# Will this change to a Trainium2 kernel pass its check?

The kernel runs 3 model parts in a row (vith, minicpm2, bitnet) on the 8 cores of one Trainium2 chip. It is written with Tile and Bass and kept as a source tree under src/, which a build step joins into one file. The check builds it, runs it in the instruction-level simulator with the race detector on, and compares the outputs with a reference. The source before the change passes.

## The change

~~~diff
--- a/src/common/exchange.py
+++ b/src/common/exchange.py
@@ -10,6 +10,11 @@
 def _move(k, out, calls, how):
     got = next(k.slots)
     n = sum(k.cc.remote_dma_broadcast_einops(dst, src, remote_sem=got, **{how: pattern}) for dst, src, pattern in calls)
+    k.nth = getattr(k, "nth", -1) + 1
+    if k.nth in (0, 1, 2, 4, 6, 7, 10):
+        with k.tc.tile_critical(name=f"probe{k.nth}", done={}):
+            for v in range(2, n + 1, 2):
+                k.nc.sync.wait_ge(got.sem, v)
     k.cc.wait_inc(got, n, acquire=[out])
 def gather(k, out, mine):
     _move(k, out, [(out, mine, "R p f -> S p R f")], "repeat")
~~~

## Review

The change adds waits on got.sem at even values on the sync engine inside a critical section for some numbered moves. This look asks how src/common/exchange.py defines k.slots, _move, and the callers gather and others.

~~~text
$ cat -n src/common/exchange.py | sed -n '1,60p'
1	from contextlib import contextmanager
2	from src.common.hw import CORES, GROUP
3	SEMS = 48
4	@contextmanager
5	def opened(k, receivers):
6	    outs = [(k.sb[r] if isinstance(r, str) else r)[:] for r in receivers]
7	    with k.tc.collective(replica_groups=GROUP, shared_outs=outs, sems=SEMS) as k.cc:
8	        k.slots = iter(k.cc.sems)
9	        yield
10	def _move(k, out, calls, how):
11	    got = next(k.slots)
12	    n = sum(k.cc.remote_dma_broadcast_einops(dst, src, remote_sem=got, **{how: pattern}) for dst, src, pattern in calls)
13	    k.cc.wait_inc(got, n, acquire=[out])
14	def gather(k, out, mine):
15	    _move(k, out, [(out, mine, "R p f -> S p R f")], "repeat")
16	def swap(k, out, parts):
17	    _move(k, out, [(out, parts, "R p S f -> S p R f")], "rearrange")
18	def rows_everywhere(k, out, rows, parts):
19	    calls, at = [], 0
20	    for part in parts:
21	        calls.append((out[part.cols, :], rows[at : at + part.width, :], "R p f -> S (R p) f"))
22	        at += part.width
23	    _move(k, out, calls, "repeat")
24	def sequences_to_owner(k, mine, qkv, q_cols):
25	    q_end = CORES * q_cols
26	    q = mine[:, 0:q_end].rearrange("a (r f) -> a r f", r=CORES)
27	    kv = mine[:, q_end:].rearrange("a (c r f) -> a c r f", c=2, r=CORES)
28	    _move(k, mine, [
29	        (q, qkv[:, 0:q_cols], "R (S a) f -> S a R f"),
30	        (kv, qkv[:, q_cols:].rearrange("n (c f) -> n c f", c=2), "R (S a) c f -> S a c R f"),
31	    ], "rearrange")
32	def rows_to_owner(k, mine, cols):
33	    _move(k, mine, [(mine.rearrange("a (r f) -> a r f", r=CORES), cols, "R (S a) f -> S a R f")], "rearrange")
34	def columns_to_owner(k, mine, rows):
35	    _move(k, mine, [(mine, rows, "R a (S f) -> S (R a) f")], "rearrange")
~~~

exchange.py lines 10 to 13 show each move takes one slot, sums the broadcast results into n, and ends with one wait_inc at n. This look asks where lib/concourse defines wait_inc, remote_dma_broadcast_einops, the collective context and tile_critical.

~~~text
$ grep -rnE 'def (wait_inc|remote_dma_broadcast\w*|collective|tile_critical|wait_ge|_?einops\w*)|class \w*(Collective|RemoteSem|Critical)' lib/concourse
(library or docs, not printed)
~~~

This look asks which lines of src/ call the moves, touch critical sections, or use the sync engine.

~~~text
$ grep -rnE 'tile_critical|wait_ge|\.sync\b|gather\(|swap\(|rows_everywhere\(|_to_owner\(|opened\(|\.cc\b|k\.nth|Kernel|__slots__' src
src/main.py:5:from src.common.kernel import Kernel
src/main.py:16:    k = Kernel(tc, ins, outs, arena)
src/main.py:19:    with tc.manual_schedule(), exchange.opened(k, [*receivers, *k.dram.values()]):
src/minicpm2/output.py:19:    exchange.rows_everywhere(k, k.dram["m_out"][:, :], _rows(k, part), (part,))
src/minicpm2/output.py:22:    k.nc.sync.dma_start(k.outs[1][rows, :], k.dram["m_out"][rows, :], cond=k.is_rank0)
src/minicpm2/output.py:27:    exchange.gather(k, rows_all, _half_rows(k, half))
src/minicpm2/output.py:28:    k.nc.sync.dma_start(k.outs[1][part.cols, cols].rearrange("(r n) f -> n r f", n=part.width), rows_all)
src/minicpm2/mlp.py:62:    exchange.swap(k, k.sb[f"m_rs{part.name}"][:, :, cols], k.sb[f"m_part{part.name}"][:, :, cols])
src/minicpm2/norms.py:9:    exchange.gather(k, k.sb[f"m_hall{part.name}"][:], k.sb[f"m_h{part.name}"][:].rearrange("p t n -> p (t n)"))
src/minicpm2/oproj.py:13:    exchange.swap(k, k.sb[f"m_rs{part.name}"][:], k.sb[f"m_part{part.name}"][:])
src/schedule.py:20:    m_tables.load(k, k.nc.sync)
src/schedule.py:21:    b_tables.load(k, k.nc.sync)
src/common/section.py:12:        engine.wait_ge(line.sem, count)
src/common/section.py:28:    with k.tc.tile_critical(name=name, done=k.done):
src/common/stream.py:34:            k.nc.sync.wait_ge(sem, before)
src/common/stream.py:36:        k.nc.sync.dma_start(dst, src).then_inc(sem, 16)
src/common/stream.py:50:            k.nc.sync.wait_ge(line.sem, line.count)
src/common/vectors.py:19:    rows, sp, landed = k.sb["vec_rows"], k.nc.sync, k.tc.alloc_semaphore("vectors")
src/common/vectors.py:21:    with k.tc.tile_critical(name="vectors_load", done=done):
src/common/exchange.py:5:def opened(k, receivers):
src/common/exchange.py:7:    with k.tc.collective(replica_groups=GROUP, shared_outs=outs, sems=SEMS) as k.cc:
src/common/exchange.py:8:        k.slots = iter(k.cc.sems)
src/common/exchange.py:12:    n = sum(k.cc.remote_dma_broadcast_einops(dst, src, remote_sem=got, **{how: pattern}) for dst, src, pattern in calls)
src/common/exchange.py:13:    k.cc.wait_inc(got, n, acquire=[out])
src/common/exchange.py:14:def gather(k, out, mine):
src/common/exchange.py:16:def swap(k, out, parts):
src/common/exchange.py:18:def rows_everywhere(k, out, rows, parts):
src/common/exchange.py:24:def sequences_to_owner(k, mine, qkv, q_cols):
src/common/exchange.py:32:def rows_to_owner(k, mine, cols):
src/common/exchange.py:34:def columns_to_owner(k, mine, rows):
src/common/kernel.py:3:class Kernel:
src/vith/output.py:12:    exchange.rows_everywhere(k, k.dram["v_out"][:, :], _rows(k, part), (A, B) if part is V0 else (C,))
src/vith/output.py:14:    k.nc.sync.dma_start(k.outs[0][:, :], k.dram["v_out"][:, :], cond=k.is_rank0)
src/vith/embed.py:7:    pid = k.nc.sync.partition_id()
src/vith/embed.py:10:        k.nc.sync.dma_start(k.sb["v_xtok"][part.slots, :], k.ins["vith_x"][bass.ds(pid * part.width + part.first, part.width), :])
src/vith/norms.py:6:    exchange.gather(k, k.sb[f"v_hall{part.name}"][:], k.sb[f"v_h{part.name}"][:].rearrange("p t n -> p (t n)"))
src/vith/oproj.py:14:    exchange.swap(k, k.sb[f"v_rs{part.name}"][:], k.sb[f"v_part{part.name}"][:])
src/bitnet/down.py:19:    exchange.gather(k, sb["b_outall"][:], sb["b_out"][:])
src/bitnet/down.py:20:    k.nc.sync.dma_start(k.outs[2][:, :].rearrange("n (r f) -> n r f", r=CORES), sb["b_outall"][:])
src/bitnet/mix.py:24:    exchange.gather(k, k.sb["b_hall"][:], k.sb["b_mix"][:].rearrange("p t n -> p (t n)"))
(45 lines in all)
~~~

The grep listed wait_inc at lib/concourse/tile.py line 727 and remote_dma_broadcast_einops at line 952; sync waits appear in src/common/stream.py, and section.py line 12 waits on an engine passed to it. Hazards: a probe value that different peers' increments reach, a probe on a semaphore already reset or reused, and a blocked sync queue. What does wait_inc do to the semaphore?

~~~text
$ cat -n lib/concourse/tile.py | sed -n '720,798p'
(library or docs, not printed)
~~~

The src grep showed k.tc.tile_critical at src/common/section.py line 28 with done=k.done, and sync wait_ge calls in src/common/stream.py lines 34 and 50. The open hazards are intermediate probe values, semaphore reset or reuse, and sync order. What order does main.py's manual schedule set for sections?

~~~text
$ cat -n src/schedule.py | sed -n '1,80p'
1	from src.bitnet import cache as b_cache, down as b_down, mix as b_mix, mlp as b_mlp, norms as b_norms, oproj as b_oproj, qkv as b_qkv, rope as b_rope, scores as b_scores, tables as b_tables
2	from src.common import banks, consts, vectors
3	from src.common.matmul import by, warm
4	from src.common.parts import A, B, C, V0, V1
5	from src.common.section import weave
6	from src.minicpm2 import attention as m_attention, mlp as m_mlp, norms as m_norms, oproj as m_oproj, output as m_output, qkv as m_qkv, tables as m_tables
7	from src.vith import attention as v_attention, embed, mlp as v_mlp, norms as v_norms, oproj as v_oproj, output as v_output, qkv as v_qkv
8	STAGES = ["start", "v_qkv", "v_attn", "v_mlp", "m_ab", "m_c", "b_qkv", "b_attn", "b_oproj", "b_mlp", "tail", "end"]
9	def _start(k, stream):
10	    embed.load(k)
11	    embed.load_vectors(k)
12	    weave(k, "clear", vectors.clear(k), (v_qkv.clear(k), 0, 1))
13	    consts.build(k)
14	    stream.now(3)
15	    vectors.load(k)
16	    weave(k, "embed", embed.turn(k))
17	    for half in (V0, V1):
18	        weave(k, f"v_first{half.name}", v_norms.first(k, half), (warm(k, 4, 2, 2), 0, 1))
19	        v_norms.share(k, half)
20	    m_tables.load(k, k.nc.sync)
21	    b_tables.load(k, k.nc.sync)
22	    m_tables.build(k)
23	    weave(k, "warm_start", warm(k, 4, 1, 5))
24	    weave(k, "vectors", vectors.turn(k, 3))
25	    for half in (V0, V1):
26	        weave(k, f"v_bias{half.name}", v_norms.add_bias(k, half, "vith_b_o"))
27	    weave(k, "warm_first", warm(k, 4, 1, 8))
28	def _vith(k, stream):
29	    k.stage = "v_qkv"
30	    weave(k, "v_qkv0", v_qkv.run(k, V0, "vqk"), (stream.beside(6), 0, 1))
31	    weave(k, "v_kv1", v_qkv.run(k, V1, "vk"), (stream.beside(4), 0, 1), (m_tables.turn(k, banks.TURNS), 0, 1), (b_tables.build(k), 1, 1))
32	    k.stage = "v_attn"
33	    ready = {}
34	    attn = v_attention.cut(k, ready)
35	    q1, oproj0 = v_qkv.run(k, V1, "q", ready, every=5, late=True), v_oproj.run(k, V0, (*banks.PRODUCTS, banks.SUM), lambda: attn.count(("taken", 3)))
36	    weave(k, "v_attn", attn.steps(), (q1, 0, 1), (stream.beside(7), 0, 1), (warm(k, banks.SUM, 4, 1), 4, 1), (by(5, oproj0), 7, 1))
37	    v_oproj.share(k, V0)
38	    weave(k, "v_oproj1", v_oproj.run(k, V1, banks=banks.HIGH))
39	    v_oproj.share(k, V1)
40	    keys = [(lo, min(60, lo + 8), (0, 1, 3, 4)[i % 4], i % 2 == 0) for i, lo in enumerate(range(0, 60, 8))]
41	    weave(k, "v_keys", b_cache.turns(k, keys[:6]))
42	    weave(k, "v_norm0", v_norms.second(k, V0), (warm(k, 5, 3, 2), 0, 1))
43	    v_norms.share(k, V0)
44	    weave(k, "v_norm1", v_norms.second(k, V1), (b_cache.turns(k, keys[6:]), 1, 1), (warm(k, 5, 3, 2), 0, 1), (m_mlp.clear(k), 3, 1), (m_attention.clear(k), 3, 1))
45	    v_norms.share(k, V1)
46	    weave(k, "v_warm", warm(k, 5, 1, 7))
47	    k.stage = "v_mlp"
48	    weave(k, "v_up0", v_mlp.up(k, V0), (stream.beside(3), 1, 1))
49	    weave(k, "v_down0", v_mlp.down(k, V0), (stream.beside(4), 0, 1))
50	    v_oproj.share(k, V0)
51	    weave(k, "v_up1", v_mlp.up(k, V1, banks=banks.HIGH[:2]), (stream.beside(3), 2, 1))
52	    weave(k, "v_down1", v_mlp.down(k, V1, every=5), (_v0_to_m(k), 1, 1))
53	    m_norms.share(k, A)
54	    m_norms.share(k, B)
55	    v_oproj.share(k, V1)
56	def _v0_to_m(k):
57	    yield from v_output.finish(k, V0)
58	    for part in (A, B):
59	        yield from m_norms.first(k, part, k.dve.count)
60	def _v1_to_m(k):
61	    yield from v_output.finish(k, V1)
62	    yield from m_norms.first(k, C, k.dve.count)
63	def _minicpm2(k, stream):
64	    k.stage = "m_ab"
65	    qkv_b, attn = m_qkv.cut(k, B), m_attention.cut(k, (A, B), gap=2)
66	    weave(k, "m_qkva", warm(k, 2, 1, 8), (m_qkv.cut(k, A, m_qkv.WIDE).steps(), 0, 1), (qkv_b.steps(1), 0, 1), (m_norms.keep_input(k, A), 0, 1))
67	    weave(k, "m_attna", attn.steps(6), (qkv_b.steps(), 0, 1), (stream.beside(6, 2), 0, 1), (warm(k, 2, 6, 1), 0, 1))
68	    weave(k, "m_oproja", m_oproj.run(k, A), (attn.steps(1), 3, 1))
69	    m_oproj.share(k, A)
70	    weave(k, "m_firstc", _v1_to_m(k), (attn.steps(2), 0, 2), (m_norms.keep_input(k, B), 3, 1), (warm(k, 0, 4, 1), 0, 1))
71	    m_norms.share(k, C)
72	    weave(k, "m_norm2a", m_norms.second(k, A), (attn.steps(2), 0, 1), (m_norms.keep_input(k, C), 2, 1), (warm(k, 0, 4, 1), 0, 1))
73	    m_norms.share(k, A)
74	    weave(k, "m_attnb", attn.steps(), (v_output.turn(k, V0, (2, 2)), 0, 1), (warm(k, 0, 3, 2), 0, 1))
75	    weave(k, "m_gatea", m_mlp.gate_up(k, A, every=12).steps(), (stream.beside(6), 0, 1))
76	    v_output.store(k, V0)
77	    weave(k, "m_downa", m_mlp.down(k, A))
78	    m_oproj.share(k, A)
79	    weave(k, "m_oprojb", m_oproj.run(k, B, banks=banks.HIGH))
80	    m_oproj.share(k, B)
~~~

tile.py lines 737 to 749 say that wait_inc on one of a block's own slots, without block_collective, declares a gain, executes nothing itself, and makes later reads and writes of the acquired buffers wait; schedule.py lines 16 to 80 give the first part of the move order. Where do the simulator and lib state the rule on semaphore races, ambiguous waits, and remote increments?

~~~text
$ grep -rnE '[Ss]emaphore race|SemaphoreRace|semaphore_race|sem_race|(different|ambiguous|unordered|concurrent) (increment|inc|update)|increments? (that|which|may|can) |wait.*(could|can|may) be (met|satisfied)' lib/concourse
(library or docs, not printed)
~~~

The semaphore race hazard is open on the simulator's rule. What do the docs pages say about waits on intermediate semaphore values and about races on semaphores?

~~~text
$ grep -rnE '[Ss]emaphore.*rac|rac.*[Ss]emaphore|[Rr]ace detector|intermediate' docs
(library or docs, not printed)
~~~

The lib/concourse grep pointed to race_detector.pyi line 42, which names SemaphoreRace; the docs grep pointed to 05-dma-engines.md line 152, which says, among other things, that of one DMA's 16 completion increments a lower count does not show which bytes are there. This look asks what race_detector.pyi says triggers SemaphoreRace.

~~~text
$ cat -n lib/concourse/race_detector.pyi | sed -n '1,80p'
(library or docs, not printed)
~~~

The docs grep pointed to programming-models/02-tile.md, line 135, about critical sections waiting at entry. race_detector.pyi lines 1 to 80 do not show what triggers SemaphoreRace. What do lines 122 to 184 say on a critical section's entry, on semaphores in done, and on waits for collective slots inside it?

~~~text
$ cat -n docs/trainium-docs/programming-models/02-tile.md | sed -n '122,184p'
(library or docs, not printed)
~~~

race_detector.pyi lines 41 and 42 name SemaphoreRace without its trigger; 02-tile.md line 135 says done= takes away the entry wait and the drain, with exceptions at lines 159 and 160, and line 174, for sections with done=, leaves to the kernel the order of what other cores add to a semaphore, by a handshake inside the section, as such additions are not held back until an earlier section has reached its count. The intermediate-value hazard is open. Which library lines say that arrivals of several senders make a count below the total ambiguous, or permit it?

~~~text
$ grep -rnE '(any|arrival|arrive in) order.*(wait|sem|count|arriv)|(partial|lower|smaller|intermediate) (count|value|total)|race detector.*(wait|sem|count|increment)|(wait|semaphore|increment).*race detector|which (peer|sender|increment)|detector (flags|rejects|refuses|reports|raises|requires)' lib/concourse
(library or docs, not printed)
~~~

The grep found no rule on partial counts, and pointed to integration.py line 438, a detector rejection of a next signal, and dve_spec.py line 1466, unrelated. An earlier grep pointed to bass.py line 811. By how much does each sender raise remote_sem?

~~~text
$ cat -n lib/concourse/bass.py | sed -n '808,880p'
(library or docs, not printed)
~~~

The grep on partial counts pointed to integration.py line 438, on the detector rejecting the next signal on certain semaphores. The intermediate-value hazard is still open. What do lines 415 to 470 say the detector needs between a wait and the next increments on a semaphore?

~~~text
$ cat -n lib/concourse/kernels/custom_comms/integration.py | sed -n '415,470p'
(library or docs, not printed)
~~~

bass.py lines 811 to 846 show the broadcast converting its two access patterns and forwarding to the Rust part, so the increment per sender was not shown; integration.py lines 431 to 439, on rdh_group_entry's barrier semaphores, say the detector rejects the next signal there unless what follows the hook lets no core leave the section before all cores of its group are past the hook. The partial-count hazard, the build's cycle check and the sync order remain open. Does the check report a race on these probes' semaphores?

## Verdict

1. The change alters _move in src/common/exchange.py: for seven numbered moves, a critical section with done={} makes the sync engine wait on got.sem at 2, 4 and each further even value up to n, ahead of the marker wait_inc(got, n).
2. Before, line 13 announced the full count n. tile.py lines 739 to 746 say that later reads and writes of an acquired buffer, here out, wait for the arrivals, and that the default marker itself executes nothing.
3. Slot reuse: lines 8 and 11 draw a fresh slot for each move from one iterator over 48, so moves share no slot. What clears a slot was not read; open, likely harmless.
4. Deadlock: src/main.py line 19 opens a manual schedule, and 02-tile.md says that in such a region without engines= each engine issues its instructions in the written order, which the default scheduler keeps. The sends stand ahead of the probe, so a cycle is unlikely, but the lowering of the critical section and the Pool queue were not read; open.
5. Data: the probes touch no tile and the final wait is kept, so wrong values are unlikely.
6. Semaphore race weighs most. The slot is fed by broadcasts from 8 cores, and no line read orders those against each other. A value below n can likely be reached by different senders' increments, and later increments are not ordered behind the wait on sync. integration.py lines 436 to 439 show a rejection for lack of order, stated for rdh_group_entry's barrier semaphores and not for these slots. Its rule for partial counts and the increment per sender were not found, so this stays open, weighed as likely to fire.

Forecast: semaphore race.

## The check

~~~text
tile_stack_vith_minicpm2_bitnet.py: 51 modules, 1858 lines
E   concourse.bass_interp.WorkerRaceCondition: Worker process crashed during simulation: 2 (exit code 1), 3 (exit code 1), 4 (exit code 1), 5 (exit code 1), 6 (exit code 1), 8 (exit code 1)
E   Worker 2 raised bass_rust.SemaphoreRace: core 4 (I-475) increments semaphore 113:collective_0_88 from 2 to 4 and is ordered neither after SP (I-483)'s wait for it >= 2 nor after core 1 (I-475) (incremented it to 2), which that wait counted: on hardware it may land first and be what that wait saw instead.
E   (The other workers' errors are in this exception's `raised`, and on stderr.)
1 failed
~~~

## Finding the cause

The check answered that the probes race: core 4's increment of collective_0_88 from 2 to 4 is unordered with the SP wait for 2 that counted core 1's increment. This patch keeps one probe per selected move, on the full count n. Does a wait for all arrivals pass the check?

The message names semaphore 113:collective_0_88. SP (I-483) waits for it at 2; core 1 (I-475) raised it to 2 and core 4 (I-475) raised it from 2 to 4. The senders do not order their increments against each other, so either one could be the one that satisfies the wait for 2. In src/common/exchange.py, line 11 of the old source takes one slot for the move, and the broadcasts of all cores raise that slot. The added loop, for v in range(2, n + 1, 2), makes k.nc.sync wait at counts below n, which identify no sender. The declared count of wait_inc is the whole n, which needs every announced arrival. The line of the change that set it off is the for loop around k.nc.sync.wait_ge(got.sem, v).

~~~diff
--- a/src/common/exchange.py
+++ b/src/common/exchange.py
@@ -13,8 +13,7 @@
     k.nth = getattr(k, "nth", -1) + 1
     if k.nth in (0, 1, 2, 4, 6, 7, 10):
         with k.tc.tile_critical(name=f"probe{k.nth}", done={}):
-            for v in range(2, n + 1, 2):
-                k.nc.sync.wait_ge(got.sem, v)
+            k.nc.sync.wait_ge(got.sem, n)
     k.cc.wait_inc(got, n, acquire=[out])
 def gather(k, out, mine):
     _move(k, out, [(out, mine, "R p f -> S p R f")], "repeat")
~~~

The check likely passes. The wait at n needs all announced increments, so no choice of sender remains, and the moves draw separate slots. The remaining risk is that the sync wait delays later loads or that the scheduler finds a cycle.

~~~text
tile_stack_vith_minicpm2_bitnet.py: 51 modules, 1857 lines
Relative error of output 0 in the simulator: 3.357e-03
Relative error of output 1 in the simulator: 3.805e-03
Relative error of output 2 in the simulator: 6.495e-03
1 passed
~~~

## Why

In src/common/exchange.py the change made the sync engine wait on got.sem at 2, 4 and on by twos up to n in seven numbered moves. The check raised a SemaphoreRace on collective_0_88: SP's wait for at least 2 counted core 1's increment, but core 4's increment from 2 to 4 was ordered neither after that wait nor after core 1's, so it might land first and be what the wait saw. With one wait at n in the same moves, the check passed. The patch removed the lower waits together, so the runs do not isolate which other counts or moves would race.

In these runs, sync waits in _move that began below the full count of a slot raised by several cores failed at 2, while no sync wait there, or one at n in seven moves, passed.

Read before the verdict: src/common/exchange.py:1-60, lib/concourse/tile.py:720-798, src/schedule.py:1-80, lib/concourse/race_detector.pyi:1-80, docs/trainium-docs/programming-models/02-tile.md:122-184, lib/concourse/bass.py:808-880, lib/concourse/kernels/custom_comms/integration.py:415-470.
